# Will this change to a Trainium2 kernel pass its check?

The kernel runs 3 model parts in a row (starcoder3, gmlpb, pe) on the 8 cores of one Trainium2 chip. It is written with Tile and Bass and kept as a source tree under src/, which a build step joins into one file. The check builds it, runs it in the instruction-level simulator with the race detector on, and compares the outputs with a reference. The source before the change passes.

## The change

~~~diff
--- a/src/pe/attend.py
+++ b/src/pe/attend.py
@@ -17,7 +17,7 @@
         bank=bank,
         last=head == HEADS - 1,
     )
-def run(k):
+def run(k, extra):
     m = k.mem
     weights, turned = Ring([f"pe_p{i}" for i in range(3)]), Ring([f"pe_pT{i}" for i in range(3)])
     att, banks = Attention(k, Ring([0, 1]), weights, turned, Ring([2, 3]), m["small"]), Ring([6, 7])
@@ -28,7 +28,8 @@
         parts.group(f"pe_part{t}", m[f"pe_part{t}"][:, cols], pairs, mixed[t])
     def pieces(i):
         t, one = divmod(i - HEADS - 1, HEADS)
-        return [lambda mixed: project(t, one, mixed)] if 0 <= t < TILES else []
+        others = [lambda mixed, work=extra.pop(0): work(banks)] if extra else []
+        return others + ([lambda mixed: project(t, one, mixed)] if 0 <= t < TILES else [])
     def mixed_out(t):
         return m["pe_mix"][:, P * t : P * t + P], k.bank(OUT[t % 2])[:, 0:P]
     def everything():
--- a/src/pe/layer.py
+++ b/src/pe/layer.py
@@ -17,28 +17,27 @@
     y1 = Output(k, "y1", lambda t: m["gm_y"][16 * t : 16 * t + 16, :], 512, k.outs[1][:, :], range(4))
     halves = [m[f"pe_out{j}"] for j in range(COLS)]
     y2 = LastOutput(k, halves, lambda t, cols: m[f"pe_y{cols.start // 512}"][16 * t : 16 * t + 16, :], k.outs[2], range(TILES))
-    with meeting(k, [m["pe_h"][:], *k.rest.buffers(range(3, 5)), y1.all[:]]) as meet:
+    with meeting(k, [m["pe_h"][:], y1.all[:]]) as meet:
         rows.collect(k, 1, lambda: m["gm_x"][:], "gm_y")
         enter.stats(k)
         enter.norm(k)
         meet.gather_turned(m["pe_h"][:], m["pe_h_own"])
-        k.rest.send(meet, range(3, 5))
         y1.send(meet)
-    k.stream.hold(["pe_h"])
-    late_loads(k)
     enter.tables(k)
     for one in (*before, y1):
         one.write()
     k.rest.fill("pe_h")
     qkv.run(k)
     k.rest.fill("pe_qkv")
+    late_loads(k)
     recv = [m[f"pe_recv{t}"][:] for t in range(TILES)]
     high = [k.rest.output(range(2)), k.rest.output(range(2, 5))]
-    with meeting(k, recv + [m["pe_h2"][:], high[0].all[:]]) as meet:
-        high[0].send(meet)
-        attend.run(k)
+    with meeting(k, recv + [m["pe_h2"][:], high[0].all[:], *k.rest.buffers(range(3, 5))]) as meet:
+        k.rest.send(meet, range(3, 5))
+        attend.run(k, k.rest.pieces(2))
         send_parts(k, meet)
         k.rest.fill("pe_parts")
+        high[0].send(meet)
         with section(k, "pe_mid"):
             sums, turns = Ring([0, 1]), Ring([2, 3])
             ready = owned.collect_attention(k, sums)
--- a/src/schedule.py
+++ b/src/schedule.py
@@ -15,8 +15,8 @@
     k.stream, k.side_stream = Stream(k, "sp", k.sp, 12), Stream(k, "act", k.act, 5)
     with k.tc.manual_schedule():
         program(k)
-GAPS = {"upA": 2, "low": 3, "gm_norm": 1, "gm_h": 3, "gm_stats": 3, "gm_parts": 3}
-GAPS |= {"pe_h": 3, "pe_qkv": 2, "pe_parts": 1, "pe_h2": 4}
+GAPS = {"upA": 2, "low": 3, "gm_norm": 1, "gm_h": 2, "gm_stats": 2, "gm_parts": 2}
+GAPS |= {"pe_h": 4, "pe_qkv": 2, "pe_parts": 3, "pe_h2": 5}
 def program(k):
     k.rest = Rest(k, GAPS)
     setup.matrices(k)
--- a/src/starcoder3/layer.py
+++ b/src/starcoder3/layer.py
@@ -36,7 +36,6 @@
     for c in (A, B):
         residual.add_bias(k, c, "b_o")
     q.run(k)
-    k.stream.send([loads.w_down(k, b) for b in range(3)])
 def attention(k):
     m, woven = k.mem, attend.Woven(k)
     outs = [m[f"sc_recv{t}"][:] for t in range(TILES)] + [m[f"sc_h2{c.name}{half}"][:] for c in (A, B) for half in range(2)]
@@ -49,6 +48,8 @@
         woven.extra = [lambda mixed, j=j: sum_piece(mixed, j) for j in range(COLS)]
         woven.run("sc_att2", 1)
         attend.send(k, meet, [2])
+        k.stream.hold(["sc_recv2"])
+        k.stream.send([loads.w_down(k, b) for b in range(3)])
         woven.run("sc_att3", 2)
         residual.norm(k, A)
         woven.run("sc_att4", 1)
--- a/src/starcoder3/rest.py
+++ b/src/starcoder3/rest.py
@@ -38,6 +38,10 @@
                 down.high_rows(k, (A, B)[i // PIECES], 1 + i % PIECES, banks, i % 2)
             banks.over(k)
         self.summed = steps.stop
+    def pieces(self, n):
+        steps = range(self.summed, self.summed + n)
+        self.summed = steps.stop
+        return [lambda banks, i=i: down.high_rows(self.k, (A, B)[i // PIECES], 1 + i % PIECES, banks, True) for i in steps]
     def output(self, tiles):
         k = self.k
         chunk = A if tiles.start < B.first else B
~~~

## Review

The diff moves rest.send, adds pieces in src/starcoder3/rest.py and changes GAPS counts. How do fill, send, buffers, output and summed in src/starcoder3/rest.py use the ring, the banks and the step counts that the new pieces method shares?

~~~text
$ cat -n src/starcoder3/rest.py | sed -n '1,70p'
1	from src.common.order import Ring, section
2	from src.common.parts import Parts
3	from src.common.root import Output
4	from src.starcoder3 import down
5	from src.starcoder3.config import A, B, COLS, TILES
6	PIECES = COLS - 1
7	class Rest:
8	    def __init__(self, k, gaps):
9	        self.k, self.gaps, self.made, self.sent, self.summed, self.turn = k, gaps, 0, 0, 0, 0
10	    def fill(self, gap):
11	        n = self.gaps[gap]
12	        if not n:
13	            return
14	        k, groups = self.k, range(self.made, min(self.made + n, PIECES * TILES))
15	        if not groups:
16	            return self.sums(n)
17	        self.turn += 1
18	        with section(k, f"sc_rest{self.turn}"):
19	            parts = Parts(k, Ring([6, 7]), ("act",))
20	            for g in groups:
21	                down.group(k, parts, g // PIECES, 1 + g % PIECES)
22	            parts.banks.over(k)
23	        self.made = groups.stop
24	    def buffers(self, tiles):
25	        return [self.k.mem[f"sc_high_recv{t}"][:] for t in tiles]
26	    def send(self, meet, tiles):
27	        assert tiles.stop * PIECES <= self.made
28	        down.send(self.k, meet, "high", tiles)
29	        self.sent = tiles.stop
30	    def sums(self, n):
31	        k, last = self.k, PIECES if self.sent < TILES else 2 * PIECES
32	        steps = range(self.summed, min(self.summed + n, last))
33	        if not steps or self.sent < A.n:
34	            return
35	        with section(k, f"sc_sums{self.summed}"):
36	            banks = Ring([6, 7])
37	            for i in steps:
38	                down.high_rows(k, (A, B)[i // PIECES], 1 + i % PIECES, banks, i % 2)
39	            banks.over(k)
40	        self.summed = steps.stop
41	    def output(self, tiles):
42	        k = self.k
43	        chunk = A if tiles.start < B.first else B
44	        def rows(t):
45	            first = 16 * (t - chunk.first)
46	            return k.mem[f"sc_x1{chunk.name}"][first : first + 16, :]
47	        out = k.outs[0][128 * tiles.start : 128 * tiles.stop, 512:]
48	        return Output(k, f"y0_high{tiles.start}", rows, 512 * COLS, out, tiles, 512)
~~~

The file showed that fill makes groups until PIECES * TILES, then falls into sums, and that send asserts tiles.stop * PIECES <= made. Following down.group, down.send and down.high_rows from lines 21, 28 and 38, which tiles, engines and memory does each read and write?

~~~text
$ cat -n src/starcoder3/down.py | sed -n '1,70p'
1	from src.common.collect import add_parts, shifted
2	from src.starcoder3.config import A, B, CHUNKS, COLS, P, ROWS, UP_BLOCKS
3	def group(k, parts, t, j, ready=None):
4	    m, chunk = k.mem, A if t < B.first else B
5	    hid, at = m[f"sc_hid{chunk.name}"], P * (t - chunk.first)
6	    pairs = [(hid[:, b, at : at + P], m[f"sc_wdown{b}"][:, 512 * j : 512 * j + 512]) for b in range(UP_BLOCKS)]
7	    if j == 0:
8	        parts.group(f"sc_low_part{t}", m[f"sc_low_part{t}"][:], pairs, ready)
9	    else:
10	        out = m[f"sc_high_part{t}"][:, 512 * (j - 1) : 512 * j]
11	        parts.group(f"sc_high_part{t}", out, pairs, ready)
12	def send(k, meet, which, tiles):
13	    for t in tiles:
14	        meet.scatter_rows(k.mem[f"sc_{which}_recv{t}"][:], k.mem[f"sc_{which}_part{t}"][:])
15	def low_rows(k, bank):
16	    m, cols = k.mem, slice(0, 512)
17	    received = [m[f"sc_low_recv{t}"][:] for t in range(5)]
18	    residual = [(shifted(k, c.rows, 16 * c.first, ROWS), m[f"sc_x1{c.name}"][:, cols]) for c in CHUNKS]
19	    psum, summed = add_parts(k, bank, received, ROWS, residual)
20	    k.DVE.wait(summed)
21	    return k.DVE.mark(k.dve.tensor_copy(m["sc_y0"][:], psum))
22	def high_rows(k, chunk, j, banks, on_act):
23	    m, rows, cols, bank = k.mem, chunk.rows, slice(512 * j, 512 * j + 512), banks.take(k.PE)
24	    x1 = m[f"sc_x1{chunk.name}"]
25	    received = [m[f"sc_high_recv{t}"][:, 512 * (j - 1) : 512 * j] for t in chunk.tiles]
26	    residual = m["ident"][0:rows, 0:rows], x1[:, cols]
27	    psum, summed = add_parts(k, bank, received, rows, [residual])
28	    line, copy = (k.ACT, k.act.copy) if on_act else (k.DVE, k.dve.tensor_copy)
29	    line.wait(summed)
30	    point = line.mark(copy(x1[:, cols], psum))
31	    banks.free(point)
32	    return point
33	assert COLS == 6
~~~

The file showed high_rows reads sc_high_recv for chunk.tiles and x1, writes x1, and group reads sc_hid and sc_wdown. From the diff's second file, src/pe/layer.py is opened: in what order do the fills, sends, meetings and outputs stand around the moved send?

~~~text
$ cat -n src/pe/layer.py | sed -n '1,80p'
1	from src.common.exchange import meeting
2	from src.common.order import Ring, section
3	from src.common.parts import Parts
4	from src.common.root import LastOutput, Output
5	from src.gmlpb import rows
6	from src.pe import attend, enter, loads, mlp, owned, qkv
7	from src.pe.config import COLS, TILES
8	def early_loads(k):
9	    k.stream.send([loads.tables(k), loads.w_qkv(k), loads.weights(k, "o"), loads.biases(k)])
10	def late_loads(k):
11	    k.stream.send([loads.scales(k), loads.weights(k, "up"), loads.weights(k, "down")])
12	def send_parts(k, meet):
13	    for t in range(TILES):
14	        meet.scatter_rows(k.mem[f"pe_recv{t}"][:], k.mem[f"pe_part{t}"][:])
15	def run(k, before):
16	    m = k.mem
17	    y1 = Output(k, "y1", lambda t: m["gm_y"][16 * t : 16 * t + 16, :], 512, k.outs[1][:, :], range(4))
18	    halves = [m[f"pe_out{j}"] for j in range(COLS)]
19	    y2 = LastOutput(k, halves, lambda t, cols: m[f"pe_y{cols.start // 512}"][16 * t : 16 * t + 16, :], k.outs[2], range(TILES))
20	    with meeting(k, [m["pe_h"][:], *k.rest.buffers(range(3, 5)), y1.all[:]]) as meet:
21	        rows.collect(k, 1, lambda: m["gm_x"][:], "gm_y")
22	        enter.stats(k)
23	        enter.norm(k)
24	        meet.gather_turned(m["pe_h"][:], m["pe_h_own"])
25	        k.rest.send(meet, range(3, 5))
26	        y1.send(meet)
27	    k.stream.hold(["pe_h"])
28	    late_loads(k)
29	    enter.tables(k)
30	    for one in (*before, y1):
31	        one.write()
32	    k.rest.fill("pe_h")
33	    qkv.run(k)
34	    k.rest.fill("pe_qkv")
35	    recv = [m[f"pe_recv{t}"][:] for t in range(TILES)]
36	    high = [k.rest.output(range(2)), k.rest.output(range(2, 5))]
37	    with meeting(k, recv + [m["pe_h2"][:], high[0].all[:]]) as meet:
38	        high[0].send(meet)
39	        attend.run(k)
40	        send_parts(k, meet)
41	        k.rest.fill("pe_parts")
42	        with section(k, "pe_mid"):
43	            sums, turns = Ring([0, 1]), Ring([2, 3])
44	            ready = owned.collect_attention(k, sums)
45	            owned.norm(k, ready, turns)
46	            sums.over(k)
47	            turns.over(k)
48	        meet.gather_turned(m["pe_h2"][:], m["pe_h2_own"])
49	        k.rest.fill("pe_h2")
50	    with meeting(k, recv + [high[1].all[:]] + [half[:] for half in halves]) as meet:
51	        high[1].send(meet)
52	        with section(k, "pe_mlp"):
53	            banks, parts = Ring([0, 1, 2, 3]), Parts(k, Ring([4, 5, 6, 7]))
54	            ready = mlp.up(k, banks)
55	            mlp.down(k, parts, ready[-1])
56	            banks.over(k)
57	            parts.banks.over(k)
58	        send_parts(k, meet)
59	        for one in high:
60	            one.write()
61	        for j in range(COLS):
62	            with section(k, f"pe_end{j}"):
63	                x4 = m["pe_x4"][:, 512 * j : 512 * j + 512]
64	                k.over(owned.collect_piece(k, 1, j, m[f"pe_y{j}"][:], x4, Ring([j])), f"pe_y{j}")
65	            y2.send(meet, j)
66	    for j in range(COLS):
67	        y2.write(j)
~~~

The order shows that late_loads loses the hold on pe_h, and that the attention meeting now owns the high_recv buffers of tiles 3 and 4. Group counts hang on which gaps precede line 25 and the new send. From the GAPS names in the diff: where does src/ call fill, send, sums, output and hold?

~~~text
$ grep -rnE 'rest\.|\.hold\(|stream\.send|late_loads|early_loads|^(A|B|COLS|TILES|CHUNKS|PIECES|UP_BLOCKS|HEADS|OUT|LAYERS) ?=|^TILES|^A, B|w_down' src
src/starcoder3/config.py:6:TILES, WINDOW_TILES = 5, 4
src/starcoder3/config.py:7:UP_BLOCKS = HIDDEN // CORES // P
src/starcoder3/config.py:10:COLS = WIDTH // 512
src/starcoder3/config.py:19:A, B = Chunk("A", 0, 2), Chunk("B", 2, 3)
src/starcoder3/config.py:20:CHUNKS = (A, B)
src/starcoder3/layer.py:14:    k.stream.send([loads.rows(k)])
src/starcoder3/layer.py:15:    k.side_stream.send([loads.affine(k), loads.vectors(k), loads.rotation(k), loads.bias_kv(k)])
src/starcoder3/layer.py:16:    k.stream.send([load for g in range(4) for load in loads.w_kv(k, g)] + [loads.w_q(k, g) for g in range(4)])
src/starcoder3/layer.py:20:    k.stream.send([(name, dmas)] + gm_loads.biases(k))
src/starcoder3/layer.py:32:    k.stream.hold(["sc_h3"])
src/starcoder3/layer.py:33:    k.stream.send(loads.residual(k))
src/starcoder3/layer.py:34:    k.stream.send([loads.w_o(k, h) for h in range(3)] + [loads.w_up(k, g) for g in range(4)])
src/starcoder3/layer.py:39:    k.stream.send([loads.w_down(k, b) for b in range(3)])
src/starcoder3/layer.py:73:    k.stream.hold(["sc_recv4"])
src/starcoder3/layer.py:74:    k.stream.send([loads.w_down(k, b) for b in range(3, UP_BLOCKS)])
src/starcoder3/layer.py:98:        k.rest.fill("upA")
src/starcoder3/layer.py:104:        k.rest.fill("low")
src/starcoder3/rest.py:6:PIECES = COLS - 1
src/starcoder3/loads.py:31:def w_down(k, b):
src/starcoder3/loads.py:32:    return whole(k, f"sc_wdown{b}", k.ins["starcoder3_w_down"][P * b : P * b + P, :])
src/starcoder3/attend.py:7:OUT = (4, 5)
src/pe/config.py:7:UP_BLOCKS = HIDDEN // CORES // P
src/pe/config.py:8:COLS = WIDTH // 512
src/pe/layer.py:8:def early_loads(k):
src/pe/layer.py:9:    k.stream.send([loads.tables(k), loads.w_qkv(k), loads.weights(k, "o"), loads.biases(k)])
src/pe/layer.py:10:def late_loads(k):
src/pe/layer.py:11:    k.stream.send([loads.scales(k), loads.weights(k, "up"), loads.weights(k, "down")])
src/pe/layer.py:20:    with meeting(k, [m["pe_h"][:], *k.rest.buffers(range(3, 5)), y1.all[:]]) as meet:
src/pe/layer.py:25:        k.rest.send(meet, range(3, 5))
src/pe/layer.py:27:    k.stream.hold(["pe_h"])
src/pe/layer.py:28:    late_loads(k)
src/pe/layer.py:32:    k.rest.fill("pe_h")
src/pe/layer.py:34:    k.rest.fill("pe_qkv")
src/pe/layer.py:36:    high = [k.rest.output(range(2)), k.rest.output(range(2, 5))]
src/pe/layer.py:41:        k.rest.fill("pe_parts")
src/pe/layer.py:49:        k.rest.fill("pe_h2")
src/pe/attend.py:7:OUT = (4, 5)
src/gmlpb/layer.py:14:        k.stream.send(loads.w_in(k, b) + loads.w_out(k, b) + [loads.positions(k, b)])
src/gmlpb/layer.py:15:    k.stream.send(loads.late_biases(k))
src/gmlpb/layer.py:22:    k.rest.fill("gm_norm")
(48 lines in all)
~~~

The list gave A two tiles and B three, and named src/starcoder3/layer.py lines 32 and 73 and src/pe/layer.py line 27 for holds, and src/starcoder3/layer.py lines 98 and 104 for upA and low. From the moved w_down send of the diff: which meetings stand around lines 14 to 74?

~~~text
$ cat -n src/starcoder3/layer.py | sed -n '12,91p'
12	from src.starcoder3.config import A, B, COLS, TILES, UP_BLOCKS
13	def first_loads(k):
14	    k.stream.send([loads.rows(k)])
15	    k.side_stream.send([loads.affine(k), loads.vectors(k), loads.rotation(k), loads.bias_kv(k)])
16	    k.stream.send([load for g in range(4) for load in loads.w_kv(k, g)] + [loads.w_q(k, g) for g in range(4)])
17	def other_vectors(k):
18	    name, dmas = k.vec.loads(1, gm_loads.vectors(k) + pe_loads.vectors(k))
19	    dmas += k.vec.own_loads(1, gm_loads.own_vectors(k), GM_BLOCKS, GM_OWN)
20	    k.stream.send([(name, dmas)] + gm_loads.biases(k))
21	def queries(k):
22	    m = k.mem
23	    with meeting(k, [m[f"sc_h{g}"][:] for g in range(4)] + [m["sc_k_raw"][:], m["sc_v"][:]]) as meet:
24	        warm(k, 34, "start")
25	        ln1.affine(k)
26	        ln1.run(k)
27	        ln1.send(k, meet)
28	        kv.run(k)
29	        kv.send(k, meet)
30	        ln1.vectors(k)
31	        ln1.tables(k)
32	    k.stream.hold(["sc_h3"])
33	    k.stream.send(loads.residual(k))
34	    k.stream.send([loads.w_o(k, h) for h in range(3)] + [loads.w_up(k, g) for g in range(4)])
35	    other_vectors(k)
36	    for c in (A, B):
37	        residual.add_bias(k, c, "b_o")
38	    q.run(k)
39	    k.stream.send([loads.w_down(k, b) for b in range(3)])
40	def attention(k):
41	    m, woven = k.mem, attend.Woven(k)
42	    outs = [m[f"sc_recv{t}"][:] for t in range(TILES)] + [m[f"sc_h2{c.name}{half}"][:] for c in (A, B) for half in range(2)]
43	    with meeting(k, outs) as meet:
44	        woven.run("sc_att0", 10)
45	        attend.send(k, meet, [0, 1])
46	        def sum_piece(mixed, j):
47	            residual.piece_stats(k, A, j, residual.collect_piece(k, A, j, woven.banks))
48	        woven.run("sc_att1", 2)
49	        woven.extra = [lambda mixed, j=j: sum_piece(mixed, j) for j in range(COLS)]
50	        woven.run("sc_att2", 1)
51	        attend.send(k, meet, [2])
52	        woven.run("sc_att3", 2)
53	        residual.norm(k, A)
54	        woven.run("sc_att4", 1)
55	        parts = Parts(k, Ring([6, 7]), ("act",))
56	        def last_pieces(half):
57	            attend.project(k, parts, TILES - 1, half)
58	            parts.banks.over(k)
59	        residual.turn_and_send(k, A, meet, [1, 2, 3], last_pieces)
60	        with section(k, "sc_att5"):
61	            for j in range(2, COLS):
62	                attend.project(k, parts, TILES - 1, j)
63	            parts.banks.over(k)
64	        attend.send(k, meet, range(3, TILES))
65	        residual.add_bias(k, A, "b_down")
66	        gm_layer.vectors(k)
67	        up.blocks(k, A, 0)
68	        sum_b(k)
69	        up.blocks(k, A, 1, range(2))
70	        residual.turn_and_send(k, B, meet, [0, 1, 6, 7])
71	        up.blocks(k, A, 1, range(2, UP_BLOCKS))
72	        residual.add_bias(k, B, "b_down")
73	    k.stream.hold(["sc_recv4"])
74	    k.stream.send([loads.w_down(k, b) for b in range(3, UP_BLOCKS)])
75	    gm_layer.weights(k)
76	    for b in range(2):
77	        gm_positions.permute(k, b)
78	def sum_b(k):
79	    with section(k, "sc_sumB"):
80	        sums = Ring([6, 7])
81	        for j in range(COLS):
82	            residual.piece_stats(k, B, j, residual.collect_piece(k, B, j, sums))
83	        sums.over(k)
84	    residual.norm(k, B)
85	def low_columns(k, tiles, meet):
86	    with section(k, f"sc_low{tiles[0]}"):
87	        parts = Parts(k, Ring([4, 5, 6]))
88	        for t in tiles:
89	            down.group(k, parts, t, 0)
90	        parts.banks.over(k)
91	    down.send(k, meet, "low", tiles)
~~~

The printed part of the same list, 40 of its 48 lines, ended at src/gmlpb/layer.py line 22 with the rest.fill of gm_norm. From GAPS in the diff, which lowers gm_h, gm_stats and gm_parts: how often does each of these gaps fill, and where do the first sends of the high parts stand?

~~~text
$ cat -n src/gmlpb/layer.py | sed -n '1,60p'
1	from src.common.exchange import meeting
2	from src.common.order import section
3	from src.common.root import Output
4	from src.common.setup import turn_vectors, warm
5	from src.gmlpb import features, loads, rows
6	from src.gmlpb.config import ROWS, TILES
7	from src.pe import layer as pe_layer
8	from src.pe.config import SCALE
9	def vectors(k):
10	    with section(k, "gm_vectors"):
11	        turn_vectors(k, 1, 5, scaled=[("pe_b_q", SCALE)])
12	def weights(k):
13	    for b in range(2):
14	        k.stream.send(loads.w_in(k, b) + loads.w_out(k, b) + [loads.positions(k, b)])
15	    k.stream.send(loads.late_biases(k))
16	def buffers(k, b):
17	    m = k.mem
18	    return [m[f"gm_h{b}"][:], m[f"gm_allstats{b}"][:]] + [m[f"gm_recv{b}{t}"][:] for t in range(TILES)]
19	def block(k, b, x, meet, late):
20	    m = k.mem
21	    rows.stats(k, b, x)
22	    k.rest.fill("gm_norm")
23	    rows.turn(k, b, x)
24	    meet.gather(m[f"gm_h{b}"][:], m["gm_h_own"][:], "R q b t -> S q b R t")
25	    k.rest.fill("gm_h")
26	    features.gates(k, b)
27	    stats, all_ = m["gm_stats"][:].rearrange("p t s -> p (t s)"), m[f"gm_allstats{b}"][:]
28	    meet.gather(all_.rearrange("p c t s -> p c (t s)"), stats, "R p f -> S p R f")
29	    late()
30	    features.values(k, b)
31	    k.rest.fill("gm_stats")
32	    warm(k, 6, f"mix{b}")
33	    features.normalize(k, b)
34	    features.mix(k, b)
35	    features.output(k, b)
36	    for t in range(TILES):
37	        meet.scatter_rows(m[f"gm_recv{b}{t}"][:], m[f"gm_part{t}"][:])
38	    k.rest.fill("gm_parts")
39	def run(k):
40	    m = k.mem
41	    low = Output(k, "y0_low", lambda t: m["sc_y0"][16 * t : 16 * t + 16, :], 512, k.outs[0][:, 0:512], range(5))
42	    outs = buffers(k, 0) + buffers(k, 1) + k.rest.buffers(range(3)) + [low.all[:]]
43	    with meeting(k, outs) as meet:
44	        block(k, 0, lambda: m["sc_y0"][0:ROWS, :], meet, lambda: low.send(meet))
45	        pe_layer.early_loads(k)
46	        rows.collect(k, 0, lambda: m["sc_y0"][0:ROWS, :], "gm_x")
47	        block(k, 1, lambda: m["gm_x"][:], meet, lambda: k.rest.send(meet, range(3)))
48	    return low
~~~

The lines show gm_h, gm_stats and gm_parts in block, run twice; with upA 2 and low 3 likely once, made is 15 at send(range(3)) and 25 after pe_qkv. Open hazards: memory of late loads, of sc_wdown0 to 2 and of longer-lived sc_high_part, and arrival waits. Where in src/ are these tiles placed?

~~~text
$ grep -rnE 'sc_wdown|sc_high_part|sc_high_recv|sc_hid|pe_recv|pe_part|late|def place|after\(|def (hold|send|scatter_rows|meeting)' src
src/starcoder3/down.py:5:    hid, at = m[f"sc_hid{chunk.name}"], P * (t - chunk.first)
src/starcoder3/down.py:6:    pairs = [(hid[:, b, at : at + P], m[f"sc_wdown{b}"][:, 512 * j : 512 * j + 512]) for b in range(UP_BLOCKS)]
src/starcoder3/down.py:10:        out = m[f"sc_high_part{t}"][:, 512 * (j - 1) : 512 * j]
src/starcoder3/down.py:11:        parts.group(f"sc_high_part{t}", out, pairs, ready)
src/starcoder3/down.py:12:def send(k, meet, which, tiles):
src/starcoder3/down.py:25:    received = [m[f"sc_high_recv{t}"][:, 512 * (j - 1) : 512 * j] for t in chunk.tiles]
src/starcoder3/kv.py:28:def send(k, meet):
src/starcoder3/plan.py:5:def place(k, s):
src/starcoder3/plan.py:21:    at("sc_hidA", [128, UP_BLOCKS, 256], BF16, places["att"], ("sc_upA", "gm_1"))
src/starcoder3/plan.py:22:    at("sc_hidB", [128, UP_BLOCKS, 384], BF16, places["att"] + 3072, ("sc_upA", "gm_1"))
src/starcoder3/plan.py:30:        at(f"sc_high_part{t}", [128, 512 * (COLS - 1)], BF16, RB + SLOT * t + 1024, ("gm_0", "pe_in"))
src/starcoder3/plan.py:31:        at(f"sc_high_recv{t}", [128, 512 * (COLS - 1)], BF16, RD + 5120 * t, ("gm_0", "end"))
src/starcoder3/plan.py:47:        at(f"sc_wdown{b}", [128, WIDTH], BF16, base + SLOT * (b % 3), (first, "gm_1"))
src/starcoder3/rest.py:25:        return [self.k.mem[f"sc_high_recv{t}"][:] for t in tiles]
src/starcoder3/rest.py:26:    def send(self, meet, tiles):
src/starcoder3/up.py:14:        hid = m[f"sc_hid{chunk.name}"][:, b, :]
src/starcoder3/loads.py:32:    return whole(k, f"sc_wdown{b}", k.ins["starcoder3_w_down"][P * b : P * b + P, :])
src/starcoder3/attend.py:35:        late = i - HEADS - 1
src/starcoder3/attend.py:36:        if late < 0:
src/starcoder3/attend.py:38:        t, first = late // HEADS, 2 * (late % HEADS)
src/starcoder3/attend.py:46:def send(k, meet, tiles):
src/starcoder3/ln1.py:28:def send(k, meet):
src/pe/owned.py:9:    psum, summed = add_parts(k, bank, [m[f"pe_recv{t}"][:, cols] for t in range(TILES)], ROWS, [bias])
src/pe/layer.py:10:def late_loads(k):
src/pe/layer.py:12:def send_parts(k, meet):
src/pe/layer.py:14:        meet.scatter_rows(k.mem[f"pe_recv{t}"][:], k.mem[f"pe_part{t}"][:])
src/pe/layer.py:28:    late_loads(k)
src/pe/layer.py:35:    recv = [m[f"pe_recv{t}"][:] for t in range(TILES)]
src/pe/layer.py:41:        k.rest.fill("pe_parts")
src/pe/mlp.py:24:            parts.group(f"pe_part{t}", m[f"pe_part{t}"][:, cols], pairs, ready)
src/pe/plan.py:4:def place(k, places):
src/pe/plan.py:32:        at(f"pe_part{t}", [128, WIDTH], BF16, RA + 12800 + 2048 * t, ("pe_att", "pe_mlp"))
src/pe/plan.py:33:        at(f"pe_recv{t}", [128, WIDTH], BF16, RA + 18944 + 2048 * t, ("pe_att", "pe_mlp"))
src/pe/attend.py:28:        parts.group(f"pe_part{t}", m[f"pe_part{t}"][:, cols], pairs, mixed[t])
src/schedule.py:19:GAPS |= {"pe_h": 3, "pe_qkv": 2, "pe_parts": 1, "pe_h2": 4}
src/common/arena.py:17:    def place(self, name, shape, dtype, offset, life):
src/common/stream.py:6:    def hold(self, names):
src/common/stream.py:13:    def send(self, loads):
src/common/setup.py:6:def place(k, offset):
src/common/root.py:6:    def send(self, meet):
(49 lines in all)
~~~

The grep showed sc_hidA, sc_hidB and sc_wdown declared live to gm_1 and sc_high_part to pe_in, while groups 19 to 24 now likely run in pe_h and pe_qkv; the diff edits no plan. From lines 21 to 47 of src/starcoder3/plan.py: what are the exact offsets and strides of these tiles?

~~~text
$ cat -n src/starcoder3/plan.py | sed -n '1,55p'
1	from src.common.kern import BF16, F32
2	from src.starcoder3.config import A, B, CHUNKS, COLS, GROUPS, HALF, HEADS, KT, ROWS, TILES, TOKENS, UP_BLOCKS, WIDTH
3	SLOT = 6144
4	RA, RB, RC, RD, RE, RF, S = 0, 31232, 61952, 92672, 129536, 147968, 166400
5	def place(k, s):
6	    at = k.mem.place
7	    weights(at)
8	    first_norm(at)
9	    for i, c in enumerate(CHUNKS):
10	        at(f"sc_x1{c.name}", [c.rows, WIDTH], BF16, s + 6144 * i, ("start", "end"))
11	    s += 12288
12	    at("sc_bias_kv", [1, 512], BF16, s, ("start", "sc_kv"))
13	    places = {"bias0": s, "att": s + 4096, "mix": s + 16640, "h2own": s + 20480, "end": s + 24320}
14	    attention(at, places)
15	    for h in range(2):
16	        at(f"sc_h2A_own{h}", [128, HALF, A.rows], BF16, places["bias0"] + 2048 + 768 * h, ("sc_collectA", "sc_upA"))
17	        own = places["end"] + 3200 if h else places["h2own"] + 2560
18	        at(f"sc_h2B_own{h}", [128, HALF, B.rows], BF16, own, ("sc_collectA", "sc_upA"))
19	        at(f"sc_h2A{h}", [128, 8, HALF, A.rows], BF16, RA + 6400 * h, ("sc_collectA", "sc_upA"))
20	        at(f"sc_h2B{h}", [128, 8, HALF, B.rows], BF16, RA + 12800 + 9216 * h, ("sc_collectA", "sc_upB"))
21	    at("sc_hidA", [128, UP_BLOCKS, 256], BF16, places["att"], ("sc_upA", "gm_1"))
22	    at("sc_hidB", [128, UP_BLOCKS, 384], BF16, places["att"] + 3072, ("sc_upA", "gm_1"))
23	    at("sc_n2A", [A.rows, WIDTH], BF16, RB, ("sc_collectA", "sc_collectA"))
24	    at("sc_n2B", [48, WIDTH], BF16, RB + SLOT, ("sc_collectA", "sc_upA"))
25	    for t in range(TILES):
26	        at(f"sc_part{t}", [128, WIDTH], BF16, RB + SLOT * t, ("sc_att", "sc_att" if t < 2 else "sc_collectA"))
27	        at(f"sc_recv{t}", [128, WIDTH], BF16, RC + SLOT * t, ("sc_att", "sc_collectA"))
28	        at(f"sc_low_part{t}", [128, 512], BF16, RB + SLOT * t, ("sc_upB", "gm_0"))
29	        at(f"sc_low_recv{t}", [128, 512], BF16, RC + SLOT * t, ("sc_upA", "gm_0"))
30	        at(f"sc_high_part{t}", [128, 512 * (COLS - 1)], BF16, RB + SLOT * t + 1024, ("gm_0", "pe_in"))
31	        at(f"sc_high_recv{t}", [128, 512 * (COLS - 1)], BF16, RD + 5120 * t, ("gm_0", "end"))
32	    at("sc_affine", [128, 4, KT], F32, places["end"] + 2560, ("start", "sc_upA"))
33	    at("vec_rows1", [128, 128], BF16, places["end"] + 2944, ("start", "sc_upA"))
34	    at("sc_affine_raw", [128, 4, KT], BF16, RC + 4 * SLOT + 1280, ("start", "sc_ln1"))
35	    at("sc_y0", [ROWS, 512], BF16, places["end"], ("gm_0", "end"))
36	    return places
37	def weights(at):
38	    for g in range(4):
39	        at(f"sc_wk{g}", [128, 6, 256], BF16, RB + SLOT * g, ("start", "sc_kv"))
40	        at(f"sc_wv{g}", [128, 6, 256], BF16, RB + SLOT * g + 3072, ("start", "sc_kv"))
41	        at(f"sc_wq{g}", [128, 6, 384], BF16, RE + 4608 * g, ("start", "sc_q"))
42	        at(f"sc_wup{g}", [128, 6, 768], BF16, RD + 9216 * g, ("start", "sc_upB"))
43	    for h in range(HEADS):
44	        at(f"sc_wo{h}", [128, WIDTH], BF16, RF + SLOT * h, ("start", "sc_collectA"))
45	    for b in range(UP_BLOCKS):
46	        base, first = (RE, "sc_att") if b < 3 else (RF, "sc_upA")
47	        at(f"sc_wdown{b}", [128, WIDTH], BF16, base + SLOT * (b % 3), (first, "gm_1"))
48	def first_norm(at):
49	    at("sc_x", [ROWS, WIDTH], BF16, RC, ("start", "sc_ln1"))
50	    at("sc_n", [ROWS, WIDTH], BF16, RC + SLOT, ("start", "sc_ln1"))
51	    own, all_ = RC + 2 * SLOT, RA
52	    for g, n in enumerate(GROUPS):
53	        at(f"sc_h_own{g}", [128, n, ROWS], BF16, own, ("start", "sc_kv"))
54	        at(f"sc_h{g}", [128, 8, n, ROWS], BF16, all_ + 256 * (g == 3), ("start", "sc_q"))
55	        own, all_ = own + 160 * n, all_ + 1280 * n
~~~

The grep also named src/pe/plan.py as the place of pe_part and pe_recv, in lives from pe_att. With sc_hid and sc_wdown now read beyond gm_1, which tiles of this file start in pe_in or pe_att, at what offsets, and does one cover the old bytes?

~~~text
$ cat -n src/pe/plan.py | sed -n '1,60p'
1	from src.common.kern import BF16, F32
2	from src.pe.config import COLS, KT, ROWS, TILES, TOKENS, UP_BLOCKS, WIDTH
3	from src.starcoder3.plan import RA, RC, RD, RE, RF, SLOT
4	def place(k, places):
5	    at, s = k.mem.place, places["att"]
6	    at("pe_wqkv", [128, KT, 384], BF16, RC, ("gm_1", "pe_in"))
7	    at("pe_wo", [128, 1, WIDTH], BF16, RC + 2 * SLOT, ("gm_1", "pe_att"))
8	    at("pe_wup", [128, KT, 512], BF16, RE + 8192, ("pe_in", "pe_mlp"))
9	    at("pe_wdown", [128, UP_BLOCKS, WIDTH], BF16, RF, ("pe_in", "pe_mlp"))
10	    at("pe_scales", [ROWS, 2, WIDTH], BF16, RF + 8192, ("pe_in", "pe_mlp"))
11	    at("pe_bias", [33, WIDTH], BF16, RC + 2 * SLOT + 2048, ("gm_1", "pe_mlp"))
12	    at("pe_rot_raw", [128, 2, TILES, 32], BF16, RC + 2 * SLOT + 4096, ("gm_1", "pe_in"))
13	    at("pe_rot_wide", [128, 2, TILES, 128], BF16, RC + 2 * SLOT + 4480, ("gm_1", "pe_in"))
14	    at("pe_cos", [128, TOKENS], BF16, RC + 4 * SLOT, ("gm_1", "pe_in"))
15	    at("pe_sin", [128, TOKENS], BF16, RC + 4 * SLOT + 1024, ("gm_1", "pe_in"))
16	    at("pe_n", [ROWS, 512], BF16, places["h2own"], ("pe_in", "pe_in"))
17	    at("pe_h_own", [128, KT, ROWS], BF16, places["h2own"] + 1024, ("pe_in", "pe_in"))
18	    at("pe_h2_own", [128, KT, ROWS], BF16, places["h2own"] + 1792, ("pe_mid", "pe_mid"))
19	    at("pe_h", [128, 8, KT, ROWS], BF16, RA, ("pe_in", "pe_in"))
20	    at("pe_h2", [128, 8, KT, ROWS], BF16, RA + 6144, ("pe_mid", "pe_mlp"))
21	    at("pe_q", [128, TOKENS], BF16, s, ("pe_in", "pe_att"))
22	    at("pe_k", [128, TOKENS], BF16, s + 768, ("pe_in", "pe_att"))
23	    at("pe_v", [128, TILES, 128], BF16, s + 1536, ("pe_in", "pe_att"))
24	    for i in range(3):
25	        at(f"pe_raw{i}", [128, TOKENS], BF16, s + 2304 + 768 * i, ("pe_in", "pe_in"))
26	        at(f"pe_p{i}", [128, TOKENS], BF16, s + 7680 + 768 * i, ("pe_att", "pe_att"))
27	        at(f"pe_pT{i}", [128, TOKENS], BF16, s + 9984 + 768 * i, ("pe_att", "pe_att"))
28	    for i in range(4):
29	        at(f"pe_turn{i}", [128, TOKENS], BF16, s + 4608 + 768 * i, ("pe_in", "pe_in"))
30	    at("pe_mix", [128, TOKENS], BF16, places["mix"], ("pe_att", "pe_att"))
31	    for t in range(TILES):
32	        at(f"pe_part{t}", [128, WIDTH], BF16, RA + 12800 + 2048 * t, ("pe_att", "pe_mlp"))
33	        at(f"pe_recv{t}", [128, WIDTH], BF16, RA + 18944 + 2048 * t, ("pe_att", "pe_mlp"))
34	    at("pe_x4", [ROWS, WIDTH], F32, RA + 25088, ("pe_mid", "pe_mlp"))
35	    at("pe_t", [ROWS, WIDTH], F32, RD + 25600, ("pe_mid", "pe_mlp"))
36	    at("pe_n2", [ROWS, WIDTH], BF16, RD + 29696, ("pe_mid", "pe_mid"))
37	    at("pe_hid", [128, UP_BLOCKS, TOKENS], BF16, places["mix"] + 768, ("pe_mlp", "pe_mlp"))
38	    for j in range(COLS):
39	        at(f"pe_y{j}", [ROWS, 512], BF16, RD + 31744 + 1024 * j, ("pe_mlp", "end"))
40	        at(f"pe_out{j}", [128, TILES, 512], BF16, RA + 3072 * j, ("pe_mlp", "end"))
41	    assert COLS == 2
~~~

The grep pointed to src/common/arena.py line 17 for place with a life argument. Whether the lives merely check the plan or order the accesses decides the hazard: what does place do with the life, the offsets and the tiles that share bytes?

~~~text
$ cat -n src/common/arena.py | sed -n '1,60p'
1	import math
2	from concourse import mybir
3	from src.stages import WHEN
4	SLAB = 207 * 1024
5	class Placed:
6	    def __init__(self, name, handle, touch):
7	        self.name, self.handle, self.touch, self.shape = name, handle, touch, handle.shape
8	    def __getitem__(self, key):
9	        self.touch(self.name, self.handle)
10	        return self.handle[key]
11	class Arena:
12	    def __init__(self, nc, touch):
13	        self.nc, self.touch = nc, touch
14	        self.base = -(-nc.sbuf_base // 32) * 32
15	        nc.alloc_sbuf_tensor("arena", [128, SLAB], mybir.dt.uint8)
16	        self.placed, self.tensors = [], {}
17	    def place(self, name, shape, dtype, offset, life):
18	        size, life = math.prod(shape[1:]) * mybir.dt.size(dtype), (WHEN[life[0]], WHEN[life[1]])
19	        assert offset % 32 == 0 and offset + size <= SLAB, (name, offset, size)
20	        for other, at, length, lives in self.placed:
21	            apart = at + length <= offset or offset + size <= at or lives[1] < life[0] or life[1] < lives[0]
22	            assert apart, f"{name} {offset, size, life} meets {other} {at, length, lives}"
23	        self.placed.append((name, offset, size, life))
24	        handle = self.nc.alloc_sbuf_tensor_at(name, list(shape), dtype, offset=self.base + offset)
25	        self.tensors[name] = Placed(name, handle, self.touch)
26	    def __getitem__(self, name):
27	        return self.tensors[name]
~~~

The lives only check offsets: sc_hidB starts at att+3072, where pe_raw1 (att+3072), pe_raw2 (att+3840) and pe_turn0 (att+4608) lie with lives from pe_in. Groups 23 and 24 read sc_hidB after qkv.run. From these names and arena line 13: who writes pe_raw and pe_turn, and where is touch defined?

~~~text
$ grep -rnE 'touch|pe_raw|pe_turn|sc_rest|tick_owner|SIZE|^TOKENS|TOKENS =|HIDDEN,|HIDDEN =|WIDTH =|WIDTH, |rest\.fill\(' src
src/starcoder3/config.py:2:TOKENS, WIDTH, HIDDEN, CORES = 640, 3072, 6144, 8
src/starcoder3/layer.py:98:        k.rest.fill("upA")
src/starcoder3/layer.py:104:        k.rest.fill("low")
src/starcoder3/rest.py:18:        with section(k, f"sc_rest{self.turn}"):
src/pe/config.py:2:TOKENS, WIDTH, HIDDEN, CORES = 384, 1024, 4096, 8
src/pe/layer.py:32:    k.rest.fill("pe_h")
src/pe/layer.py:34:    k.rest.fill("pe_qkv")
src/pe/layer.py:41:        k.rest.fill("pe_parts")
src/pe/layer.py:49:        k.rest.fill("pe_h2")
src/pe/plan.py:25:        at(f"pe_raw{i}", [128, TOKENS], BF16, s + 2304 + 768 * i, ("pe_in", "pe_in"))
src/pe/plan.py:29:        at(f"pe_turn{i}", [128, TOKENS], BF16, s + 4608 + 768 * i, ("pe_in", "pe_in"))
src/pe/attend.py:42:    assert COLS == HEADS and TOKENS == P * TILES
src/pe/qkv.py:17:        raws, banks = Ring([f"pe_raw{i}" for i in range(3)]), Ring([3, 4])
src/pe/qkv.py:18:        rotation = Rotation(k, "pair_turn", raws, [f"pe_turn{i}" for i in range(4)], banks)
src/common/kern.py:15:        self.section_id, self.touched, self.listed = 0, None, None
src/common/kern.py:16:        self.mem = Arena(nc, self.touch)
src/common/kern.py:22:    def touch(self, name, tensor):
src/common/kern.py:23:        if self.touched is not None:
src/common/kern.py:24:            self.touched[name] = tensor
src/common/kern.py:34:        self.touch(i, self.banks[i])
src/common/arena.py:6:    def __init__(self, name, handle, touch):
src/common/arena.py:7:        self.name, self.handle, self.touch, self.shape = name, handle, touch, handle.shape
src/common/arena.py:9:        self.touch(self.name, self.handle)
src/common/arena.py:12:    def __init__(self, nc, touch):
src/common/arena.py:13:        self.nc, self.touch = nc, touch
src/common/arena.py:25:        self.tensors[name] = Placed(name, handle, self.touch)
src/common/order.py:37:    k.touched, k.listed, done = {}, {}, {}
src/common/order.py:40:        for name, tensor in k.touched.items():
src/common/order.py:47:    k.touched = k.listed = None
src/gmlpb/config.py:2:POSITIONS, WIDTH, HALF, CORES = 512, 512, 1536, 8
src/gmlpb/layer.py:22:    k.rest.fill("gm_norm")
src/gmlpb/layer.py:25:    k.rest.fill("gm_h")
src/gmlpb/layer.py:31:    k.rest.fill("gm_stats")
src/gmlpb/layer.py:38:    k.rest.fill("gm_parts")
~~~

src/pe/qkv.py lines 17 and 18 give pe_raw and pe_turn to Rotation in qkv.run, and touch records a tensor under its name while k.touched is not None; its use is at src/common/order.py lines 37 to 47. How does a section order the touched tensors?

~~~text
$ cat -n src/common/order.py | sed -n '1,75p'
1	from contextlib import contextmanager
2	class Line:
3	    def __init__(self, k, engine, name):
4	        self.k, self.engine, self.count = k, engine, 0
5	        self.sem = k.tc.alloc_semaphore(name)
6	    def mark(self, instruction):
7	        instruction.then_inc(self.sem, 1)
8	        self.count += 1
9	        return self, self.count, self.k.section_id
10	    def wait(self, *points):
11	        for point in points:
12	            if isinstance(point, list):
13	                self.wait(*point)
14	            elif point and point[2] == self.k.section_id:
15	                self.engine.wait_ge(point[0].sem, point[1])
16	    def wait_own(self):
17	        self.engine.wait_ge(self.sem, self.count)
18	class Ring:
19	    def __init__(self, buffers):
20	        self.buffers, self.credit, self.turn, self.at = list(buffers), [None] * len(buffers), 0, 0
21	    def take(self, writer):
22	        self.at = self.turn % len(self.buffers)
23	        self.turn += 1
24	        writer.wait(self.credit[self.at])
25	        return self.buffers[self.at]
26	    def free(self, points, at=None):
27	        self.credit[self.at if at is None else at] = points
28	    def over(self, k):
29	        for name, points in zip(self.buffers, self.credit):
30	            if points:
31	                k.over(points, name)
32	@contextmanager
33	def section(k, name):
34	    k.section_id += 1
35	    for line in k.lines:
36	        line.count = 0
37	    k.touched, k.listed, done = {}, {}, {}
38	    with k.tc.tile_critical(name=name, done=done):
39	        yield
40	        for name, tensor in k.touched.items():
41	            points = k.listed.get(name) or [(line, line.count) for line in k.lines if line.count]
42	            for point in points:
43	                done.setdefault((point[0].sem, point[1]), []).append(tensor[:])
44	        for line in k.lines:
45	            if line.count:
46	                done.setdefault((line.sem, line.count), [])
47	    k.touched = k.listed = None
~~~

src/common/order.py lines 37 to 45 showed that a section hands its touched tensors to tile_critical; those lines did not show whether it compares names or bytes. Either way the later groups read sc_hidB after its bytes went to pe tiles. Does the check stop there with a bad read?

## Verdict

1. The lower GAPS leave fewer groups made in the gm layer. If upA and low fill once each (likely; the lines around 98 and 104 of starcoder3/layer.py were not read), made is 2+3+(1+2+2+2)+(1+2+2+2)=19. pe_h makes groups 19-22, pe_qkv 23-24. Before, on the same count, 5+10+10=25 were made by the end of gm, 20 of them within it.
2. rest.py line 27 holds: 15 at send(range(3)), 25 at send(range(3, 5)). Sums: pieces give A steps 0-1, pe_parts 2-4, then high[0].send; pe_h2 gives B 5-9. Counts close.
3. sc_hidB (att+3072, 6*384*2=4608 bytes) and sc_hidA are declared only to gm_1 (plan.py 21-22). arena.py 20-22 checks the declared lives, which the diff leaves alone.
4. pe/plan.py puts pe_raw1 at att+3072, pe_raw2 at att+3840 and pe_turn0-3 at att+4608 to 7680: exactly sc_hidB. qkv.py 17-18 gives them to Rotation, likely their writer in qkv.run.
5. Groups 23-24 (t=4) stand after qkv.run and read hidB columns 256-383 for each block (down.py 5-6). Bytes att+3584 to 3840 for block 0 are pe_raw1's. Section order likely makes the read wait, so it comes after the overwrite: a bad read.
6. Open: waits for sc_high_recv inside the attention meeting, the moved sc_wdown load, late_loads without its hold, and banks 6-7 in attend. They weigh less.

Forecast: bad read.

## The check

~~~text
tile_stack_starcoder3_gmlpb_pe.py: 51 modules, 1763 lines
E   concourse.bass_interp.WorkerFailure: Worker process crashed during simulation: 1 (exit code 1), 2 (exit code 1), 3 (exit code 1), 4 (exit code 1), 5 (exit code 1), 6 (exit code 1), 7 (exit code 1), 8 (exit code 1)
E   Worker 1 raised RuntimeError: Attempt to read data for sbuf tensor timed_kernel/sc_hidB_180 (id: 91) accessed memory that's potentially conflicting with
E     - timed_kernel/pe_raw1_293 (debug: Some(OpDebugInfo(OpDebugInfoData { op_name: None, tensorizer_id: None, filename: Some("tile_stack_starcoder3_gmlpb_pe.py"), lineno: Some(31), bass_funcname: Some("common_arena__Arena.place"), kernel_name: Some("test_tile_stack_starcoder3_gmlpb_pe:timed_kernel"), 
E    [len(self.mem_ids) = 228]
E   caused by RuntimeError: in instruction I-7947: OpDebugInfo(OpDebugInfoData { op_name: None, tensorizer_id: None, filename: Some("tile_stack_starcoder3_gmlpb_pe.py"), lineno: Some(189), bass_funcname: Some("common_parts__Parts.group"), kernel_name: Some("test_tile_stack_starcoder3_gmlpb_pe:timed_kernel"), 
E   (The other workers' errors are in this exception's `raised`, and on stderr.)
1 failed
~~~

## Finding the cause

The run stopped where sc_hidB was read over bytes of pe_raw1, as the plan offsets gave; the waits left open stay unshown. The plan shows pe_p and pe_pT at att+7680 to att+12288 start in pe_att. From places in plan.py: which other tiles lie in att and mix, and in which lives?

~~~text
$ grep -rnE 'places\[|places = |, s \+|, s, \(' src
src/starcoder3/plan.py:10:        at(f"sc_x1{c.name}", [c.rows, WIDTH], BF16, s + 6144 * i, ("start", "end"))
src/starcoder3/plan.py:12:    at("sc_bias_kv", [1, 512], BF16, s, ("start", "sc_kv"))
src/starcoder3/plan.py:13:    places = {"bias0": s, "att": s + 4096, "mix": s + 16640, "h2own": s + 20480, "end": s + 24320}
src/starcoder3/plan.py:16:        at(f"sc_h2A_own{h}", [128, HALF, A.rows], BF16, places["bias0"] + 2048 + 768 * h, ("sc_collectA", "sc_upA"))
src/starcoder3/plan.py:17:        own = places["end"] + 3200 if h else places["h2own"] + 2560
src/starcoder3/plan.py:21:    at("sc_hidA", [128, UP_BLOCKS, 256], BF16, places["att"], ("sc_upA", "gm_1"))
src/starcoder3/plan.py:22:    at("sc_hidB", [128, UP_BLOCKS, 384], BF16, places["att"] + 3072, ("sc_upA", "gm_1"))
src/starcoder3/plan.py:32:    at("sc_affine", [128, 4, KT], F32, places["end"] + 2560, ("start", "sc_upA"))
src/starcoder3/plan.py:33:    at("vec_rows1", [128, 128], BF16, places["end"] + 2944, ("start", "sc_upA"))
src/starcoder3/plan.py:35:    at("sc_y0", [ROWS, 512], BF16, places["end"], ("gm_0", "end"))
src/starcoder3/plan.py:63:    s = places["att"]
src/starcoder3/plan.py:64:    at("sc_q", [128, HEADS, TOKENS], BF16, s, ("sc_q", "sc_att"))
src/starcoder3/plan.py:65:    at("sc_kT", [128, TOKENS], BF16, s + 3840, ("sc_q", "sc_att"))
src/starcoder3/plan.py:66:    at("sc_v", [128, TILES, 128], BF16, s + 5120, ("sc_kv", "sc_att"))
src/starcoder3/plan.py:68:        at(f"sc_p{i}", [128, 512], BF16, s + 6400 + 1024 * i, ("sc_att", "sc_att"))
src/starcoder3/plan.py:69:        at(f"sc_pT{i}", [128, 512], BF16, s + 9472 + 1024 * i, ("sc_att", "sc_att"))
src/starcoder3/plan.py:70:        at(f"sc_raw{i}", [128, 384], BF16, s + 6400 + 768 * i, ("sc_q", "sc_q"))
src/starcoder3/plan.py:72:        at(f"sc_turn{i}", [128, 384], BF16, s + 8704 + 768 * i, ("sc_q", "sc_q"))
src/starcoder3/plan.py:73:    at("sc_mix", [128, HEADS, TOKENS], BF16, places["mix"], ("sc_att", "sc_collectA"))
src/starcoder3/plan.py:74:    at("sc_cos", [128, TOKENS], BF16, places["h2own"], ("start", "sc_q"))
src/starcoder3/plan.py:75:    at("sc_sin", [128, TOKENS], BF16, places["h2own"] + 1280, ("start", "sc_q"))
src/pe/plan.py:5:    at, s = k.mem.place, places["att"]
src/pe/plan.py:16:    at("pe_n", [ROWS, 512], BF16, places["h2own"], ("pe_in", "pe_in"))
src/pe/plan.py:17:    at("pe_h_own", [128, KT, ROWS], BF16, places["h2own"] + 1024, ("pe_in", "pe_in"))
src/pe/plan.py:18:    at("pe_h2_own", [128, KT, ROWS], BF16, places["h2own"] + 1792, ("pe_mid", "pe_mid"))
src/pe/plan.py:21:    at("pe_q", [128, TOKENS], BF16, s, ("pe_in", "pe_att"))
src/pe/plan.py:22:    at("pe_k", [128, TOKENS], BF16, s + 768, ("pe_in", "pe_att"))
src/pe/plan.py:23:    at("pe_v", [128, TILES, 128], BF16, s + 1536, ("pe_in", "pe_att"))
src/pe/plan.py:25:        at(f"pe_raw{i}", [128, TOKENS], BF16, s + 2304 + 768 * i, ("pe_in", "pe_in"))
src/pe/plan.py:26:        at(f"pe_p{i}", [128, TOKENS], BF16, s + 7680 + 768 * i, ("pe_att", "pe_att"))
src/pe/plan.py:27:        at(f"pe_pT{i}", [128, TOKENS], BF16, s + 9984 + 768 * i, ("pe_att", "pe_att"))
src/pe/plan.py:29:        at(f"pe_turn{i}", [128, TOKENS], BF16, s + 4608 + 768 * i, ("pe_in", "pe_in"))
src/pe/plan.py:30:    at("pe_mix", [128, TOKENS], BF16, places["mix"], ("pe_att", "pe_att"))
src/pe/plan.py:37:    at("pe_hid", [128, UP_BLOCKS, TOKENS], BF16, places["mix"] + 768, ("pe_mlp", "pe_mlp"))
src/schedule.py:11:    places = plan.place(k, setup.place(k, plan.S))
src/common/exchange.py:13:            places = [logical_to_physical_core_id(arm.logical - rank + r, arm.node_id_4) for r in range(CORES)]
src/common/exchange.py:14:            root = PhysicalAddress.from_phys(places[0], node_id=arm.node_id_4)
src/common/exchange.py:15:            masks = [get_dma_mask_from_physical(place, places[0]) for place in places]
src/gmlpb/plan.py:5:    at, end = k.mem.place, places["end"]
src/gmlpb/plan.py:21:        at(f"gm_bo{b}", [1, 512], BF16, places["bias0"] + 1024 * b, ("sc_upA", "gm_1"))
~~~

The lives in the plans are names that arena.py line 18 looks up in WHEN from src/stages.py. Moving pe_raw and pe_turn, or extending sc_hidB and sc_wdown, depends on their order: how do gm_1, pe_in, pe_att and pe_mid follow each other?

~~~text
$ cat -n src/stages.py | sed -n '1,30p'
1	STAGES = """start sc_ln1 sc_kv sc_q sc_att sc_collectA sc_upA sc_upB gm_0 gm_1
2	pe_in pe_att pe_mid pe_mlp end""".split()
3	WHEN = {name: i for i, name in enumerate(STAGES)}
~~~

The fills of pe_h and pe_qkv stand on either side of qkv.run, where src/pe/qkv.py lines 17 and 18 name pe_raw and pe_turn. Which lines write them, in which section, and does the section's end come before the later fill?

~~~text
$ cat -n src/pe/qkv.py | sed -n '1,50p'
1	from src.common.flip import flip
2	from src.common.kern import ACT
3	from src.common.order import Ring, section
4	from src.common.rope import Rotation
5	from src.common.rows import by_tile, natural
6	from src.pe.config import KT, P, SCALE, TILES, TOKENS
7	def product(k, which):
8	    h, w = k.mem["pe_h"], k.mem["pe_wqkv"]
9	    out = k.bank(which)[:, 0:TOKENS]
10	    for kt in range(KT):
11	        moving = natural(h[:, :, kt, :], 0, TILES)
12	        last = k.pe.matmul(by_tile(out), w[:, kt, P * which : P * which + P], moving, start=kt == 0, stop=kt == KT - 1)
13	    return out, k.PE.mark(last)
14	def run(k):
15	    m = k.mem
16	    with section(k, "pe_qkv"):
17	        raws, banks = Ring([f"pe_raw{i}" for i in range(3)]), Ring([3, 4])
18	        rotation = Rotation(k, "pair_turn", raws, [f"pe_turn{i}" for i in range(4)], banks)
19	        cos, sin, begun = m["pe_cos"][:], m["pe_sin"][:], []
20	        for which, (name, scale) in enumerate((("q", SCALE), ("k", 1.0))):
21	            psum, ready = product(k, which)
22	            raw, point = rotation.start(psum, ready, k.vec(f"pe_b_{name}"), scale)
23	            k.over(point, which)
24	            begun.append((name, raw, raws.at, point))
25	            if which:
26	                psum, ready = product(k, 2)
27	                value = m[raws.take(k.ACT)]
28	                k.ACT.wait(ready)
29	                copied = k.ACT.mark(k.act.activation(value[:], psum, ACT.Identity, bias=k.vec("pe_b_v"), scale=1.0))
30	                k.over(copied, 2)
31	        for name, raw, at, point in begun:
32	            raws.at = at
33	            rotation.finish(m[f"pe_{name}"][:], raw, point, cos, sin)
34	        k.PE.wait(copied)
35	        view, turned = flip(k, 5, [value[:, P * i : P * i + P] for i in range(TILES)], m["ident"][:], P)
36	        k.ACT.wait(turned)
37	        k.over(k.ACT.mark(k.act.copy(m["pe_v"][:], view)), 5, "pe_v")
38	        banks.over(k)
~~~

These lines showed product and rotation run in section pe_qkv, which src/pe/layer.py puts before the second fill; the earlier list of places showed no tile in att between 7680 and 12544 in gm stages. Before pe_raw and pe_turn move there, src/gmlpb/plan.py, named by the grep, decides: does any gm tile lie in those bytes, in RB, RE or RF?

~~~text
$ cat -n src/gmlpb/plan.py | sed -n '1,50p'
1	from src.common.kern import BF16, F32
2	from src.gmlpb.config import KT, OWN, ROWS, TILES
3	from src.starcoder3.plan import RA, RB, RC, RD, SLOT
4	def place(k, places):
5	    at, end = k.mem.place, places["end"]
6	    for b in range(2):
7	        last = f"gm_{b}"
8	        slot, wide, small = RC + SLOT * b + 1024, RC + SLOT * (2 + b) + 1024, RC + SLOT * 4 + 1024
9	        at(f"gm_wg{b}", [128, KT, OWN], BF16, slot, ("sc_upA", last))
10	        at(f"gm_wv{b}", [128, KT, OWN], BF16, slot + 1536, ("sc_upA", last))
11	        at(f"gm_wout{b}0", [128, 512], BF16, slot + 3072, ("sc_upA", last))
12	        at(f"gm_wout{b}1", [64, 512], BF16, slot + 4096, ("sc_upA", last))
13	        at(f"gm_wposT{b}", [128, TILES, 512], BF16, wide, ("sc_upA", last))
14	        at(f"gm_c{b}1", [64, 512], BF16, wide + 4096, ("sc_upA", last))
15	        at(f"gm_c{b}0", [128, 512], BF16, small + 1024 * b, ("sc_upA", last))
16	        at(f"gm_rowsum{b}", [1, 512], BF16, small + 2048 + 1024 * b, ("sc_upA", "gm_1"))
17	        at(f"gm_wpos{b}", [128, TILES, 512], BF16, RB + SLOT * (3 + b) + 1024, ("sc_upA", "sc_upB"))
18	    for b in range(2):
19	        at(f"gm_bg{b}", [1, OWN], BF16, end + 1024 + 384 * b, ("start", "gm_1"))
20	        at(f"gm_bs{b}", [1, OWN], BF16, end + 1792 + 384 * b, ("start", "gm_1"))
21	        at(f"gm_bo{b}", [1, 512], BF16, places["bias0"] + 1024 * b, ("sc_upA", "gm_1"))
22	        at(f"gm_wperm{b}", [128, TILES, 512], BF16, RB + SLOT * (0 if b == 0 else 2) + 1024, ("sc_upA", "sc_upB"))
23	        at(f"gm_bp{b}", [1, 512], BF16, RB + SLOT * (3 + b) + 5120, ("sc_upA", "sc_upB"))
24	    low, high = RA, RA + 12800
25	    at("gm_h0", [128, KT, 8, ROWS], BF16, low, ("gm_0", "gm_1"))
26	    at("gm_h1", [128, KT, 8, ROWS], BF16, RD + 25600, ("gm_0", "gm_1"))
27	    at("gm_v", [128, TILES, OWN], BF16, low + 4096, ("gm_0", "gm_1"))
28	    at("gm_n", [128, TILES, OWN], BF16, low + 5632, ("gm_0", "gm_1"))
29	    at("gm_u0", [128, 512], BF16, low + 7168, ("gm_0", "gm_1"))
30	    at("gm_u1", [64, 512], BF16, low + 8192, ("gm_0", "gm_1"))
31	    at("gm_z0", [128, 512], BF16, low + 9216, ("gm_0", "gm_1"))
32	    at("gm_z1", [64, 512], BF16, low + 10240, ("gm_0", "gm_1"))
33	    at("gm_stats", [128, TILES, 6], F32, low + 11264, ("gm_0", "gm_1"))
34	    at("gm_allstats0", [128, 8, TILES, 6], F32, low + 11360, ("gm_0", "gm_1"))
35	    at("gm_allstats1", [128, 8, TILES, 6], F32, RD + 33792, ("gm_0", "gm_1"))
36	    at("gm_x", [ROWS, 512], F32, high, ("gm_0", "gm_1"))
37	    at("gm_rows_n", [ROWS, 512], BF16, high + 2048, ("gm_0", "gm_1"))
38	    at("gm_h_own", [128, KT, ROWS], BF16, high + 3072, ("gm_0", "gm_1"))
39	    for t in range(TILES):
40	        at(f"gm_part{t}", [128, 512], BF16, high + 3584 + 1024 * t, ("gm_0", "gm_1"))
41	        at(f"gm_recv0{t}", [128, 512], BF16, high + 7680 + 1024 * t, ("gm_0", "gm_1"))
42	        at(f"gm_recv1{t}", [128, 512], BF16, RD + 29696 + 1024 * t, ("gm_0", "gm_1"))
43	    at("gm_y", [ROWS, 512], BF16, high + 16384, ("gm_1", "end"))
~~~

Moved pe_raw and pe_turn would share bytes with pe_p and pe_pT, which the attention uses. From the diff, src/pe/attend.py also gains extra pieces that take the banks ring: which sections write pe_p?

~~~text
$ cat -n src/pe/attend.py | sed -n '1,60p'
1	from src.common.attention import Attention, Tile
2	from src.common.order import Ring
3	from src.common.parts import Parts
4	from src.common.weave import run as run_woven
5	from src.common.weave import weave
6	from src.pe.config import COLS, DIM, HEADS, P, TILES, TOKENS
7	OUT = (4, 5)
8	def query_tile(k, t, head):
9	    m, dims, bank = k.mem, slice(DIM * head, DIM * head + DIM), OUT[t % 2]
10	    return Tile(
11	        query=lambda: m["pe_q"][dims, P * t : P * t + P],
12	        keys=lambda: m["pe_k"][dims, :],
13	        masks=[],
14	        value=lambda j: m["pe_v"][:, j, dims],
15	        n=TILES,
16	        out=lambda: k.bank(bank)[dims, 0:P],
17	        bank=bank,
18	        last=head == HEADS - 1,
19	    )
20	def run(k, extra):
21	    m = k.mem
22	    weights, turned = Ring([f"pe_p{i}" for i in range(3)]), Ring([f"pe_pT{i}" for i in range(3)])
23	    att, banks = Attention(k, Ring([0, 1]), weights, turned, Ring([2, 3]), m["small"]), Ring([6, 7])
24	    parts = Parts(k, banks)
25	    def project(t, j, mixed):
26	        cols = slice(512 * j, 512 * j + 512)
27	        pairs = [(m["pe_mix"][:, P * t : P * t + P], m["pe_wo"][:, 0, cols])]
28	        parts.group(f"pe_part{t}", m[f"pe_part{t}"][:, cols], pairs, mixed[t])
29	    def pieces(i):
30	        t, one = divmod(i - HEADS - 1, HEADS)
31	        others = [lambda mixed, work=extra.pop(0): work(banks)] if extra else []
32	        return others + ([lambda mixed: project(t, one, mixed)] if 0 <= t < TILES else [])
33	    def mixed_out(t):
34	        return m["pe_mix"][:, P * t : P * t + P], k.bank(OUT[t % 2])[:, 0:P]
35	    def everything():
36	        steps = [query_tile(k, t, head) for t in range(TILES) for head in range(HEADS)]
37	        mixed = yield from weave(k, att, steps, HEADS, mixed_out, pieces)
38	        for i in range(len(steps) + 1, HEADS * (TILES + 1) + 1):
39	            for piece in pieces(i):
40	                piece(mixed)
41	        yield
42	    run_woven(k, "pe_att", att, banks, HEADS * TILES + 2, everything())
43	    assert COLS == HEADS and TOKENS == P * TILES
~~~

The diff moves rest.send, so sc_high_recv3 and sc_high_recv4 arrive inside the attention meeting, and the sums of B in pe_h2 read them there; this was left open. In src/common/exchange.py: what do meeting and scatter_rows make later reads wait for?

~~~text
$ cat -n src/common/exchange.py | sed -n '1,75p'
1	from contextlib import contextmanager
2	from concourse import mybir
3	from concourse.libnrt import PhysicalAddress, get_dma_mask_from_physical, logical_to_physical_core_id
4	from src.common.kern import CORES, EVERYONE
5	class Meeting:
6	    def __init__(self, k, cc):
7	        self.k, self.cc, self.turn = k, cc, 0
8	    def to_root(self, out, pieces):
9	        sem = self.cc.sems[self.turn]
10	        self.turn += 1
11	        for arm in self.k.tc.SwitchCoreId([mybir.EngineType.Pool]):
12	            rank = arm.logical % CORES
13	            places = [logical_to_physical_core_id(arm.logical - rank + r, arm.node_id_4) for r in range(CORES)]
14	            root = PhysicalAddress.from_phys(places[0], node_id=arm.node_id_4)
15	            masks = [get_dma_mask_from_physical(place, places[0]) for place in places]
16	            target = dict(remote_sem=sem, pid=root.pnc, routing_id=root.rid, dma_engine_mask=masks[rank])
17	            for piece, rows in pieces:
18	                self.cc.remote_dma(piece(rank), rows, **target)
19	            if rank == 0:
20	                arrivals = sum(bin(mask).count("1") for mask in masks) * len(pieces)
21	                self.cc.wait_inc(sem, arrivals, acquire=[out])
22	    def exchange(self, out, mine, whole=None, **pattern):
23	        sem = self.cc.sems[self.turn]
24	        self.turn += 1
25	        n = self.cc.remote_dma_broadcast_einops(out, mine, remote_sem=sem, **pattern)
26	        self.cc.wait_inc(sem, n, acquire=[out if whole is None else whole])
27	    def gather(self, out, mine, pattern):
28	        self.exchange(out, mine, repeat=pattern)
29	    def scatter(self, out, mine, pattern):
30	        self.exchange(out, mine, rearrange=pattern)
31	    def gather_turned(self, all_, own):
32	        self.gather(all_.rearrange("q c b t -> q c (b t)"), own[:].rearrange("q b t -> q (b t)"), "R q f -> S q R f")
33	    def scatter_rows(self, received, parts):
34	        self.scatter(received, parts, "R (S p) f -> S (R p) f")
35	@contextmanager
36	def meeting(k, outs, stream=None, n=None):
37	    with k.tc.collective(replica_groups=EVERYONE, shared_outs=outs, sems=n or len(outs), stream=stream) as cc:
38	        one = Meeting(k, cc)
39	        yield one
40	        assert one.turn == (n or len(outs)), "a semaphore of the meeting is not used"
~~~

late_loads loses its hold and the w_down load gains one in the diff; the plans put sc_wdown0 to 2 in RE, and pe_wup, pe_wdown and pe_scales in RE and RF. In src/common/stream.py, listed by an earlier grep: what do hold and send wait for?

~~~text
$ cat -n src/common/stream.py | sed -n '1,40p'
1	class Stream:
2	    def __init__(self, k, name, engine, depth):
3	        self.k, self.name, self.engine, self.turn = k, name, engine, 0
4	        self.held = k.tc.alloc_semaphore(f"{name}_held")
5	        self.ring = [k.tc.alloc_semaphore(f"{name}{i}") for i in range(depth)]
6	    def hold(self, names):
7	        done = {}
8	        with self.k.tc.tile_critical(name=f"{self.name}_hold{self.turn}", done=done):
9	            tensors = [self.k.mem[x][:] for x in names]
10	            self.engine.keepalive_nop([self.engine.lower_ap(x) for x in tensors])
11	            self.engine.nop().then_inc(self.held, 1)
12	            done[(self.held, 1)] = tensors
13	    def send(self, loads):
14	        assert len(loads) <= len(self.ring)
15	        done = {}
16	        with self.k.tc.tile_critical(name=f"{self.name}_{self.turn}", done=done):
17	            for name, dmas, *sources in loads:
18	                sem = self.ring[self.turn % len(self.ring)]
19	                self.turn += 1
20	                for out, in_ in dmas:
21	                    self.engine.dma_start(out=out, in_=in_).then_inc(sem, 16)
22	                done[(sem, 16 * len(dmas))] = [self.k.mem[x][:] for x in (name, *sources)]
~~~

Those lines showed hold and send order loads by tile_critical, scatter_rows acquires the received buffer, gm tiles stay out of att, and attend.run makes rings of pe_p and pe_pT only after qkv. Does the check pass when pe_raw and pe_turn lie in att+7680 to att+13056 and sc_hidB is declared live through pe_in?

The message names a read of sc_hidB that meets pe_raw1, in Parts.group. The diff's lines with gm_h, gm_stats and gm_parts at 2 in src/schedule.py leave groups to be made after gm_1; rest.fill("pe_qkv") at src/pe/layer.py, behind qkv.run, likely makes groups 23 and 24 of tile 4. Each reads columns 256 to 383 of every block of sc_hidB (src/starcoder3/down.py lines 5 and 6). qkv.run has by then used pe_raw and pe_turn (src/pe/qkv.py lines 17 and 18). src/pe/plan.py lines 25 and 29 put pe_raw1 at att+3072 and pe_turn from att+4608, on sc_hidB at att+3072 to att+7680. The plan still ends sc_hidB at gm_1 (src/starcoder3/plan.py line 22), so the arena's assertion did not object.

~~~diff
--- a/src/pe/plan.py
+++ b/src/pe/plan.py
@@ -22,11 +22,11 @@
     at("pe_k", [128, TOKENS], BF16, s + 768, ("pe_in", "pe_att"))
     at("pe_v", [128, TILES, 128], BF16, s + 1536, ("pe_in", "pe_att"))
     for i in range(3):
-        at(f"pe_raw{i}", [128, TOKENS], BF16, s + 2304 + 768 * i, ("pe_in", "pe_in"))
+        at(f"pe_raw{i}", [128, TOKENS], BF16, s + 7680 + 768 * i, ("pe_in", "pe_in"))
         at(f"pe_p{i}", [128, TOKENS], BF16, s + 7680 + 768 * i, ("pe_att", "pe_att"))
         at(f"pe_pT{i}", [128, TOKENS], BF16, s + 9984 + 768 * i, ("pe_att", "pe_att"))
     for i in range(4):
-        at(f"pe_turn{i}", [128, TOKENS], BF16, s + 4608 + 768 * i, ("pe_in", "pe_in"))
+        at(f"pe_turn{i}", [128, TOKENS], BF16, s + 9984 + 768 * i, ("pe_in", "pe_in"))
     at("pe_mix", [128, TOKENS], BF16, places["mix"], ("pe_att", "pe_att"))
     for t in range(TILES):
         at(f"pe_part{t}", [128, WIDTH], BF16, RA + 12800 + 2048 * t, ("pe_att", "pe_mlp"))
--- a/src/starcoder3/plan.py
+++ b/src/starcoder3/plan.py
@@ -19,7 +19,7 @@
         at(f"sc_h2A{h}", [128, 8, HALF, A.rows], BF16, RA + 6400 * h, ("sc_collectA", "sc_upA"))
         at(f"sc_h2B{h}", [128, 8, HALF, B.rows], BF16, RA + 12800 + 9216 * h, ("sc_collectA", "sc_upB"))
     at("sc_hidA", [128, UP_BLOCKS, 256], BF16, places["att"], ("sc_upA", "gm_1"))
-    at("sc_hidB", [128, UP_BLOCKS, 384], BF16, places["att"] + 3072, ("sc_upA", "gm_1"))
+    at("sc_hidB", [128, UP_BLOCKS, 384], BF16, places["att"] + 3072, ("sc_upA", "pe_in"))
     at("sc_n2A", [A.rows, WIDTH], BF16, RB, ("sc_collectA", "sc_collectA"))
     at("sc_n2B", [48, WIDTH], BF16, RB + SLOT, ("sc_collectA", "sc_upA"))
     for t in range(TILES):
~~~

The arena should accept the plan, because pe_p, pe_pT and pe_mix start only in pe_att, and the read of sc_hidB should find its own bytes. The check likely passes; the part least examined is the weaving of the extra pieces in the attention.

~~~text
tile_stack_starcoder3_gmlpb_pe.py: 51 modules, 1763 lines
Relative error of output 0 in the simulator: 5.283e-03
Relative error of output 1 in the simulator: 7.853e-03
Relative error of output 2 in the simulator: 8.304e-03
1 passed
~~~

The fix was run again with one part left out at a time (lines of the changed kernel):
- src/pe/plan.py:25: needed; without it: E   AssertionError: pe_raw1 (189728, 768, (10, 10)) meets sc_hidB (189728, 4608, (6, 10))
- src/pe/plan.py:29: needed; without it: E   AssertionError: pe_turn0 (191264, 768, (10, 10)) meets sc_hidB (189728, 4608, (6, 10))
- src/starcoder3/plan.py:22: not needed, the check passes without it.

What is left of the fix, which passes:

~~~diff
--- a/src/pe/plan.py
+++ b/src/pe/plan.py
@@ -22,11 +22,11 @@
     at("pe_k", [128, TOKENS], BF16, s + 768, ("pe_in", "pe_att"))
     at("pe_v", [128, TILES, 128], BF16, s + 1536, ("pe_in", "pe_att"))
     for i in range(3):
-        at(f"pe_raw{i}", [128, TOKENS], BF16, s + 2304 + 768 * i, ("pe_in", "pe_in"))
+        at(f"pe_raw{i}", [128, TOKENS], BF16, s + 7680 + 768 * i, ("pe_in", "pe_in"))
         at(f"pe_p{i}", [128, TOKENS], BF16, s + 7680 + 768 * i, ("pe_att", "pe_att"))
         at(f"pe_pT{i}", [128, TOKENS], BF16, s + 9984 + 768 * i, ("pe_att", "pe_att"))
     for i in range(4):
-        at(f"pe_turn{i}", [128, TOKENS], BF16, s + 4608 + 768 * i, ("pe_in", "pe_in"))
+        at(f"pe_turn{i}", [128, TOKENS], BF16, s + 9984 + 768 * i, ("pe_in", "pe_in"))
     at("pe_mix", [128, TOKENS], BF16, places["mix"], ("pe_att", "pe_att"))
     for t in range(TILES):
         at(f"pe_part{t}", [128, WIDTH], BF16, RA + 12800 + 2048 * t, ("pe_att", "pe_mlp"))
~~~

## Why

The lowered counts in GAPS (src/schedule.py) likely leave the last groups of down.group to the fill of pe_qkv, behind qkv.run. They read sc_hidB, whose bytes att+3072 to att+7680 src/pe/plan.py also gave to pe_raw1, pe_raw2 and pe_turn0 to pe_turn3. The run stopped at a read of sc_hidB in Parts.group, in conflict with pe_raw1. With pe_raw and pe_turn moved to att+7680 and att+9984 the check passed, even with sc_hidB still declared to gm_1. The runs do not show which group failed, nor isolate the share of pe_turn: without either move the arena's assertion stopped the build. In these runs, reading sc_hidB after qkv.run failed while pe_raw1 shared its bytes; making all groups before qkv.run, as the source before the change did, or separating the bytes, held.

Read before the verdict: src/starcoder3/rest.py:1-70, src/starcoder3/down.py:1-70, src/pe/layer.py:1-80, src/starcoder3/layer.py:12-91, src/gmlpb/layer.py:1-60, src/starcoder3/plan.py:1-55, src/pe/plan.py:1-60, src/common/arena.py:1-60, src/common/order.py:1-75.
